# Will this change to a Trainium2 kernel pass its check?

The kernel runs 3 model parts in a row (stable3, qwenmoe, mobilellm) on the 8 cores of one Trainium2 chip. It is written with Tile and Bass and kept as a source tree under src/, which a build step joins into one file. The check builds it, runs it in the instruction-level simulator with the race detector on, and compares the outputs with a reference. The source before the change passes.

## The change

~~~diff
--- a/src/mobilellm/attend.py
+++ b/src/mobilellm/attend.py
@@ -35,7 +35,7 @@
         queries.values(kit, tokens_rooted)
         scored = softmax.scores(kit, ready)
         kit.fill.take(3)
-        kit.fill.warm(ROT, 3)
+        kit.fill.warm(ROT, 2)
         shown = softmax.turn(kit, *softmax.probabilities(kit, scored, rooted))
         names = ("gq", "stat", "v_new", "qt", "turn", "sparse", "kt", "p", "fix", "pb", "pt", "dg", "pn", "mt", "tab16", "tab32", "minus_half")
         mixed = mix(kit, shown)
--- a/src/schedule.py
+++ b/src/schedule.py
@@ -23,8 +23,8 @@
             + b[2:3] + mobilellm_config.loads_out(ins) + b[3:] + stable3_rest.loads(ins) + mobilellm_config.loads_mlp(ins))
 def frees(names):
     first = [n for n in names if n.startswith("st_") and n != "st_rest" or n.startswith(("qw_gate", "qw_up"))]
-    return first + ["qw_down_a0", "qw_down_a1", "qw_down_a2", "qw_down_a3", "qw_down_a3t", "mo_qkv", "mo_k0", "mo_k1", "qw_down_b00", "qw_down_b01", "qw_down_b10", "mo_v0", "mo_v1",
-                    "qw_down_b11", "qw_down_b20", "qw_down_b21", "qw_down_b30", "mo_o", "qw_down_b31", "st_rest", "mo_gate", "mo_up", "mo_down"]
+    return first + ["qw_down_a0", "qw_down_a1", "qw_down_a2", "qw_down_a3", "qw_down_a3t", "mo_k0", "mo_qkv", "mo_k1", "qw_down_b00", "qw_down_b01", "qw_down_b10", "mo_v0", "mo_v1",
+                    "qw_down_b11", "qw_down_b20", "qw_down_b21", "mo_o", "qw_down_b30", "qw_down_b31", "st_rest", "mo_gate", "mo_up", "mo_down"]
 def run(tc, ins, outs):
     kit = Kit(tc, ins, outs)
     mem = kit.mem = Arena(kit.nc)
@@ -49,22 +49,22 @@
     nc, outs = kit.nc, kit.outs
     kit.fill = Fill(kit)
     qwenmoe.second_half(kit)
-    filled(kit, "y1", 0, warm=(2, 8))
+    keys.run(kit, 0)
+    filled(kit, "y1", 0, warm=(2, 4))
     project.run(kit, "st_rest")
     x.at("qkv parts").sequences_to_owners(mem["gq"], mem["pq"])
     x.at("second parts").halves_to_owners(mem["gots"], mem["part_a1"])
-    keys.run(kit, 0)
     keys.run(kit, 1)
-    filled(kit, "qkv", 6, warm=(2, 4))
+    filled(kit, "qkv", 6, warm=(2, 2))
     attend.run(kit, "mo_down")
     x.at("mix").slots_to_all(mem["mt_all"], mem["mt"][:].rearrange("p k t -> p (k t)"))
-    filled(kit, "mix", 13)
+    filled(kit, "mix", 10)
+    outputs.mine(kit, "y1r", ("gotf", "gots"), 1)
     out.run(kit)
     x.at("h4").slots_to_all(mem["h4r"], mem["rows4"][:])
     x.at("h4 sums").row_to_all(mem["ss_all"], mem["ss_row"])
-    outputs.mine(kit, "y1r", ("gotf", "gots"), 1)
     x.at("early rows").to_rank0([p for h in range(2) for p in mine_pieces(mem["out1"][48 * h:48 * h + 48], mem["y1r"][:, h, :], MINE)])
-    filled(kit, "h4", 11, "bo", warm=(2, 2))
+    filled(kit, "h4", 14, "bo", warm=(2, 2))
     x.at("rest parts").rows_to_owners((mem["got2"][:], mem["part_b"][:]), (mem["got_o"][:], mem["part_o"][:]))
     mlp.run(kit)
     x.at("mlp parts").halves_to_owners(mem["got4"], mem["part4"])
~~~

## Review

The change reorders names in frees, moves keys.run(kit, 0) and outputs.mine earlier, and alters the fill and warm counts. This read asks how src/schedule.py orders the phases and uses the list of frees.

~~~text
$ cat -n src/schedule.py | sed -n '1,80p'
1	from concourse.engine_type import EngineType
2	from src.common import consts, outputs, vectors
3	from src.common.arena import Arena
4	from src.common.exchange import Exchange, mine_pieces, row_pieces
5	from src.common.kit import Kit
6	from src.common.lines import Line, section
7	from src.common.stream import Stream
8	from src.mobilellm import attend, finish, keys, mlp, out, project
9	from src.mobilellm import config as mobilellm_config
10	from src.mobilellm.config import MINE
11	from src.qwenmoe import config as qwenmoe_config
12	from src.qwenmoe import head
13	from src.qwenmoe import layer as qwenmoe
14	from src.qwenmoe.fill import Fill
15	from src.stable3 import config as stable3_config
16	from src.stable3 import layer as stable3
17	from src.stable3 import rest as stable3_rest
18	def loads(ins):
19	    past = [*mobilellm_config.loads_past(ins, "k"), *mobilellm_config.loads_past(ins, "v")]
20	    into, a, b = qwenmoe_config.loads_in(ins), qwenmoe_config.loads_down(ins, "a"), qwenmoe_config.loads_down(ins, "b")
21	    return (stable3_config.loads(ins) + into[:12] + a[:2] + into[12:] + a[2:]
22	            + mobilellm_config.loads_project(ins) + [past[0], b[0], past[1], b[1], *past[2:]]
23	            + b[2:3] + mobilellm_config.loads_out(ins) + b[3:] + stable3_rest.loads(ins) + mobilellm_config.loads_mlp(ins))
24	def frees(names):
25	    first = [n for n in names if n.startswith("st_") and n != "st_rest" or n.startswith(("qw_gate", "qw_up"))]
26	    return first + ["qw_down_a0", "qw_down_a1", "qw_down_a2", "qw_down_a3", "qw_down_a3t", "mo_qkv", "mo_k0", "mo_k1", "qw_down_b00", "qw_down_b01", "qw_down_b10", "mo_v0", "mo_v1",
27	                    "qw_down_b11", "qw_down_b20", "qw_down_b21", "qw_down_b30", "mo_o", "qw_down_b31", "st_rest", "mo_gate", "mo_up", "mo_down"]
28	def run(tc, ins, outs):
29	    kit = Kit(tc, ins, outs)
30	    mem = kit.mem = Arena(kit.nc)
31	    kit.lines = {name: Line(tc, name) for name in ("xin", "vin", "small", "place", "pe", "act", "dve", "pool")}
32	    with mem.stack, tc.manual_schedule(engines={EngineType.Pool, EngineType.SP}), Exchange(kit) as x:
33	        stream = loads(ins)
34	        kit.stream = Stream(kit, stream, frees([ld.name for ld in stream]))
35	        consts.embed(kit)
36	        first_layer(kit, mem, x)
37	        second_layer(kit, mem, x)
38	        third_layer(kit, mem, x)
39	def first_layer(kit, mem, x):
40	    stable3.run(kit, "qw_up31")
41	    x.at("y0 parts").rows_to_owners((mem["got1"][:], mem["part1"][:]))
42	def second_layer(kit, mem, x):
43	    vectors.spread(kit)
44	    head.run(kit)
45	    x.at("y0").owned_to_all([mem[name] for name in qwenmoe_config.ROWS], mem["y0"], 512)
46	    qwenmoe.run(kit, "mo_v1")
47	    x.at("y1 parts").halves_to_owners(mem["gotf"], mem["part_a0"], hold=True)
48	def third_layer(kit, mem, x):
49	    nc, outs = kit.nc, kit.outs
50	    kit.fill = Fill(kit)
51	    qwenmoe.second_half(kit)
52	    filled(kit, "y1", 0, warm=(2, 8))
53	    project.run(kit, "st_rest")
54	    x.at("qkv parts").sequences_to_owners(mem["gq"], mem["pq"])
55	    x.at("second parts").halves_to_owners(mem["gots"], mem["part_a1"])
56	    keys.run(kit, 0)
57	    keys.run(kit, 1)
58	    filled(kit, "qkv", 6, warm=(2, 4))
59	    attend.run(kit, "mo_down")
60	    x.at("mix").slots_to_all(mem["mt_all"], mem["mt"][:].rearrange("p k t -> p (k t)"))
61	    filled(kit, "mix", 13)
62	    out.run(kit)
63	    x.at("h4").slots_to_all(mem["h4r"], mem["rows4"][:])
64	    x.at("h4 sums").row_to_all(mem["ss_all"], mem["ss_row"])
65	    outputs.mine(kit, "y1r", ("gotf", "gots"), 1)
66	    x.at("early rows").to_rank0([p for h in range(2) for p in mine_pieces(mem["out1"][48 * h:48 * h + 48], mem["y1r"][:, h, :], MINE)])
67	    filled(kit, "h4", 11, "bo", warm=(2, 2))
68	    x.at("rest parts").rows_to_owners((mem["got2"][:], mem["part_b"][:]), (mem["got_o"][:], mem["part_o"][:]))
69	    mlp.run(kit)
70	    x.at("mlp parts").halves_to_owners(mem["got4"], mem["part4"])
71	    for rows in (slice(0, 48), slice(48, 96)):
72	        nc.sync.dma_start(out=outs[1][rows, 0:1152], in_=mem["out1"][rows])
73	    for n, name in enumerate(qwenmoe_config.ROWS):
74	        nc.sync.dma_start(out=outs[0][:, 512 * n:512 * n + 512], in_=mem[name][:])
75	    outputs.rows(kit, "y1b", "got2", 0, 2, 448, 6, "dve")
76	    outputs.rows(kit, "y0r", "got_o", 0, 1, 512, 7, "act")
77	    filled(kit, "parts", 0, warm=(1, 5))
78	    x.at("rest rows").to_rank0(row_pieces(mem["out1b"], mem["y1b"], 2, 448) + row_pieces(mem["out0b"], mem["y0r"], 1, 512))
79	    finish.run(kit)
80	    x.at("y2 rows").to_rank0(mine_pieces(mem["out2"], mem["y2"], MINE))
~~~

The third layer, which holds the changed calls, starts at line 48, and the list of frees goes to Stream at line 34. This read asks how Stream places the loads and uses frees.

~~~text
$ cat -n src/common/stream.py | sed -n '1,80p'
1	from dataclasses import dataclass, field
2	from src.common.arena import RING, size_of
3	from src.common.kit import BF16
4	from src.common.lines import Line
5	SEMS = 8
6	def columns(dst, src, count):
7	    n = dst.shape[2] // count
8	    return [(dst[:, :, n * i:n * i + n], src[:, :, n * i:n * i + n]) for i in range(count)]
9	def by_port(dst, src, count=4):
10	    return [(dst[r:128:count], src[r:128:count]) for r in range(count)]
11	@dataclass
12	class Load:
13	    name: str
14	    shape: list
15	    pieces: object
16	    tensor: object = None
17	    ready: int = 0
18	    line: object = None
19	    after: int = 0
20	    dmas: list = field(default_factory=list)
21	class Stream:
22	    def __init__(self, kit, loads, frees):
23	        self.kit, self.loads, self.issued, self.frees, self.released = kit, loads, 0, frees, 0
24	        assert sorted(frees) == sorted(ld.name for ld in loads)
25	        self.by_name = {ld.name: ld for ld in loads}
26	        self.lines = [Line(kit.tc, f"load{i}") for i in range(SEMS)]
27	        for line in self.lines:
28	            kit.lines[line.name] = line
29	        self.freed = kit.lines["freed"] = Line(kit.tc, "freed")
30	        self.plan()
31	    def plan(self):
32	        at, spans, counts = 0, [], [0] * SEMS
33	        for i, ld in enumerate(self.loads):
34	            n = size_of(ld.shape, BF16)
35	            if at + n > RING:
36	                at = 0
37	            ld.tensor = self.kit.mem.put(f"w{i}", ld.shape, BF16, self.kit.mem.ring_at + at)
38	            ld.after = max([0] + [self.count_of(self.loads[k].name) for k, (a, b) in enumerate(spans) if a < at + n and at < b])
39	            spans.append((at, at + n))
40	            at += n
41	            ld.line, ld.dmas = self.lines[i % SEMS], ld.pieces(ld.tensor)
42	            counts[i % SEMS] += 16 * len(ld.dmas)
43	            ld.ready = counts[i % SEMS]
44	        for i in range(1, len(self.loads)):
45	            self.loads[i].after = max(self.loads[i].after, self.loads[i - 1].after)
46	    def issue(self, upto, hold=None):
47	        sync = self.kit.nc.sync
48	        for line, count in hold or ():
49	            line.wait(sync, count)
50	        last = self.loads.index(self.by_name[upto])
51	        while self.issued <= last:
52	            ld = self.loads[self.issued]
53	            if ld.after:
54	                self.freed.wait(sync, ld.after)
55	            if self.issued >= SEMS:
56	                ld.line.wait(sync, self.loads[self.issued - SEMS].ready)
57	            for dst, src in ld.dmas:
58	                count = ld.line.inc(sync.dma_start(out=dst, in_=src), 16)
59	            assert count == ld.ready
60	            self.issued += 1
61	    def wait(self, engine, name):
62	        ld = self.by_name[name]
63	        if ld.ready > ld.line.entry:
64	            ld.line.wait(engine, ld.ready)
65	        self.read.add(name)
66	        return ld.tensor
67	    def free(self, inst, name):
68	        assert self.frees[self.released] == name, (name, self.frees[self.released])
69	        self.released += 1
70	        self.freed.inc(inst)
71	    def count_of(self, name):
72	        return self.frees.index(name) + 1
73	    def begin(self):
74	        self.first, self.read = (self.released, self.issued), set()
75	    def ends(self, sec):
76	        for i in range(self.first[0], self.released):
77	            sec.ends(self.freed, i + 1, self.by_name[self.frees[i]].tensor)
78	        for ld in self.loads[self.first[1]:self.issued]:
79	            if ld.name not in self.frees[:self.released]:
80	                sec.ends(ld.line, ld.ready, ld.tensor)
~~~

Stream.free asserts that releases follow frees, and loads wait on freed counts (lines 38, 54, 68). The diff moves outputs.mine and keys.run(kit, 0) within the third layer. This read asks which tiles and lines src/mobilellm/keys.py uses and waits on.

~~~text
$ cat -n src/mobilellm/keys.py | sed -n '1,80p'
1	from src.common.evacuate import deal, ends
2	from src.common.kit import BF16
3	from src.common.lines import section
4	from src.mobilellm.config import E, KEY_FLIP, NEW, PARTS
5	BANK = 5
6	def run(kit, part):
7	    nc, mem, pe, stream = kit.nc, kit.mem, kit.lines["pe"], kit.stream
8	    begin, count, load = sum(PARTS["k"][:part]), PARTS["k"][part], f"mo_k{part}"
9	    with section(kit, f"mo_keys{part}") as sec:
10	        raw, shown = stream.wait(nc.tensor, load), []
11	        for n, first in enumerate(range(0, count, BANK)):
12	            m = min(BANK, count - first)
13	            ps = mem.bank[KEY_FLIP[part][n]][:].bitcast(BF16)
14	            for i in range(first, first + m):
15	                for half in range(2):
16	                    at = 192 * (i - first) + 96 * half
17	                    for g in range(2):
18	                        op = nc.tensor.transpose(ps[64 * g:64 * g + 64, at:at + 96], raw[:, 2 * i + g, E * half:E * half + E],
19	                                                 kit.c16["ident"][:96, 0:96], tile_position=(0, 64 * g))
20	            if first + m == count:
21	                stream.free(op, load)
22	                done = (kit.lines["freed"], stream.count_of(load))
23	            else:
24	                done = (pe, pe.inc(op))
25	            src = ps[:, 0:192 * m].rearrange("p (i h s) -> p i h s", i=m, h=2)
26	            dst = mem["kt"][:, begin + first:begin + first + m, 0:2 * (NEW + 1)].rearrange("p i (h s) -> p i h s", h=2)[:, :, :, 0:NEW]
27	            shown += deal(kit, [(*done, dst, src)], ("dve", "act")[n])
28	        ends(sec, shown, mem["kt"], mem["tab16"], *(mem.bank[b] for b in KEY_FLIP[part]))
~~~

keys.py frees mo_k0 at line 21 and writes kt through banks in KEY_FLIP, raising bank, order and wait hazards. The Stream file showed that the order of frees decides both the assertion and the load waits. This read asks how Fill takes work and in what order it releases the qw_down_b loads.

~~~text
$ cat -n src/qwenmoe/fill.py | sed -n '1,80p'
1	from src.common.evacuate import deal
2	from src.common.products import along
3	from src.common.warm import warm
4	from src.qwenmoe import down
5	from src.qwenmoe.config import A, B, DOWN_B, EXPERTS, HID
6	from src.stable3 import rest as stable3_rest
7	ORDER = (*(f"qw_down_b{e}{i}" for e in range(EXPERTS) for i in range(len(B))), "st_rest")
8	SUMS = {f"qw_down_b{EXPERTS - 1}0": 0, f"qw_down_b{EXPERTS - 1}1": 1, "st_rest": 2}
9	class Fill:
10	    def __init__(self, kit):
11	        self.kit, self.steps, self.done, self.shown, self.touched = kit, [], {}, None, {}
12	        banks = [f"bank{b}" for b in DOWN_B]
13	        for what in ORDER:
14	            if what == "qw_down_b20":
15	                self.steps.append((("place", "y0", *banks), None, lambda: down.seed(kit)))
16	            if what == "st_rest":
17	                for i in range(8):
18	                    names = (f"bank{stable3_rest.BANK}", *(("hid1",) if i else ("x_all", "tab16")))
19	                    self.steps.append((names, what if i == 7 else None, lambda i=i: stable3_rest.step(kit, i)))
20	                continue
21	            e, i = int(what[-2]), int(what[-1])
22	            for m in range(3):
23	                self.steps.append((("hid2", banks[i]), what if m == 2 else None, lambda e=e, m=m, i=i: self.product(e, m, i)))
24	    def product(self, e, m, i):
25	        kit, (_, width) = self.kit, B[i]
26	        w = kit.stream.wait(kit.nc.tensor, f"qw_down_b{e}{i}")
27	        [mm] = along(kit, [kit.mem.bank[DOWN_B[i]][:96, 0:width]], kit.mem["hid2"][:HID[m], 3 * e + m, :], [w[:HID[m], m, :]],
28	                     e == m == 0, e == EXPERTS - 1 and m == 2)
29	        return mm
30	    def take(self, count):
31	        kit, names = self.kit, set()
32	        for touched, freed, step in self.steps[:count]:
33	            mm = step()
34	            names |= {*touched}
35	            if freed:
36	                kit.stream.free(mm, freed)
37	                self.done[SUMS.get(freed)] = (kit.lines["freed"], kit.stream.count_of(freed))
38	        steps, self.steps = self.steps[:count], self.steps[count:]
39	        if steps:
40	            self.shown = (kit.lines["freed"], kit.stream.count_of(freed)) if freed else (kit.lines["pe"], kit.lines["pe"].inc(mm))
41	            self.touched |= dict.fromkeys(names, self.shown)
42	    def store(self, what):
43	        mem = self.kit.mem
44	        if what == "b":
45	            jobs = [(*self.done[i], mem["part_b"][:, a - A:a - A + width], mem.bank[b][:96, 0:width]) for i, ((a, width), b) in enumerate(zip(B, DOWN_B))]
46	            banks, shown = DOWN_B, deal(self.kit, jobs, "act dve")
47	        else:
48	            banks, shown = (stable3_rest.BANK,), deal(self.kit, [(*self.done[2], mem["part_o"][:], mem.bank[stable3_rest.BANK][:96, :])], "act")
49	        for b, at in zip(banks, shown):
50	            self.touched[f"bank{b}", at[0]] = self.touched[f"part_{what}", at[0]] = at
51	    def warm(self, bank, count):
52	        at = (self.kit.lines["pe"], self.kit.lines["pe"].inc(warm(self.kit, bank, count)))
53	        self.touched |= dict.fromkeys((f"bank{bank}", "y0", "tab16"), at)
54	    def ends(self, sec):
55	        for name, (line, count) in self.touched.items():
56	            name = name[0] if isinstance(name, tuple) else name
57	            sec.ends(line, count, self.kit.mem.bank[int(name[4:])] if name.startswith("bank") else self.kit.mem[name])
58	        self.touched = {}
~~~

The schedule passed takes and warm counts to a function named filled. This read asks how its definition uses them.

~~~text
$ cat -n src/schedule.py | sed -n '80,110p'
80	    x.at("y2 rows").to_rank0(mine_pieces(mem["out2"], mem["y2"], MINE))
81	    nc.sync.dma_start(out=outs[1][:, 1152:], in_=mem["out1b"][:])
82	    nc.sync.dma_start(out=outs[0][:, 2048:], in_=mem["out0b"][:])
83	    nc.sync.dma_start(out=outs[2][:, :], in_=mem["out2"][:])
84	def filled(kit, name, steps, stores=(), warm=None):
85	    with section(kit, f"fill_{name}") as sec:
86	        kit.fill.take(steps)
87	        for store in stores:
88	            kit.fill.store(store)
89	        if warm:
90	            kit.fill.warm(*warm)
91	        kit.fill.ends(sec)
~~~

The keys file took PARTS and KEY_FLIP from the configuration. This read asks for the banks.

~~~text
$ cat -n src/mobilellm/config.py | sed -n '1,80p'
1	from src.common.stream import Load
2	D, MINE = 1152, 144
3	SEQ, GROUPS, HEADS, E = 6, 6, 3, 64
4	HEADS_ALL = GROUPS * HEADS
5	PAIRS = SEQ * GROUPS // 2
6	BAND = 5
7	PITCH = 38
8	KEYS = 193
9	NEW = 96
10	TILES = 9
11	def row_of(i):
12	    return 32 * (i // BAND) + 6 * (i % BAND)
13	HID = 3
14	ROWS_MINE = [(0, 128), (128, 16)]
15	PROJECT = (0, 1, 2)
16	UPPER = 64
17	SUMS = 960
18	LOWER = 962
19	PQ_AT = (0, LOWER, 384, LOWER + 384, 768, LOWER + 768)
20	XT, SQ = 3, 3
21	KEY_FLIP = ((0, 1), (3, 4))
22	PARTS = {"k": (10, 8), "v": (9, 9)}
23	V, SS, FLIP, ROT, SCORES, MIX, PN, ROWS = 1, 2, 4, 7, 0, 2, 1, 3
24	def both(ap):
25	    return ap[:, 0:128].rearrange("p (i t) -> p i t", i=2)[:, :, 0:48]
26	def loads_project(ins):
27	    return [Load("mo_qkv", [128, 1920], lambda t: pieces_project(ins, t, 0))]
28	def pieces_project(ins, t, i):
29	    (first, rows), out, at = ROWS_MINE[i], [], 0
30	    for name, width in (("q", D), ("k", 384), ("v", 384)):
31	        out.append((t[:rows, at:at + width], ins[f"mobilellm_w_{name}"][first:first + rows, :]))
32	        at += width
33	    return out
34	def loads_past(ins, name):
35	    src, out, first = ins[f"mobilellm_{name}_past"].rearrange("b g (p h) e -> p (b g) (h e)", h=2), [], 0
36	    for n, pairs in enumerate(PARTS[name]):
37	        out.append(Load(f"mo_{name}{n}", [96, 2 * pairs, 128], lambda t, first=first, step=pairs:
38	                        [(t[:, i:i + step], src[:, first + i:first + i + step]) for i in (0, step)]))
39	        first += 2 * pairs
40	    return out
41	def loads_out(ins):
42	    src = ins["mobilellm_w_o"].rearrange("(k p) n -> p k n", p=E)
43	    return [Load("mo_o", [E, 2 * TILES, MINE], lambda t: [(t[:], src)])]
44	def loads_mlp(ins):
45	    out = []
46	    for name in ("gate", "up"):
47	        w = ins[f"mobilellm_w_{name}"].rearrange("(p k) n -> p (k n)", p=128)
48	        out.append(Load(f"mo_{name}", [128, TILES * 384], lambda t, w=w: [(t[:], w)]))
49	    wd = ins["mobilellm_w_down"].rearrange("(k p) n -> p k n", p=128)
50	    return out + [Load("mo_down", [128, HID, D], lambda t: [(t[:], wd)])]
~~~

The moved outputs.mine call takes y1r, gotf and gots. This read asks which lines it waits on.

~~~text
$ cat -n src/common/outputs.py | sed -n '1,80p'
1	from src.common.evacuate import deal, ends
2	from src.common.lines import section
3	from src.common.products import fold
4	def rows(kit, name, got, first, blocks, width, bank, engine):
5	    mem, pe = kit.mem, kit.lines["pe"]
6	    with section(kit, f"rows_{name}") as sec:
7	        ps = mem.bank[bank]
8	        mm = fold(kit, ps, kit.c16["fold12"][:96, :], [mem[got][:, first + width * n:first + width * n + width] for n in range(blocks)], width)
9	        shown = deal(kit, [(pe, pe.inc(mm), mem[name][:], ps[:32 * blocks, 0:width])], engine)
10	        ends(sec, shown, mem[name], mem[got], mem["tab16"], ps)
11	def mine(kit, name, gots, bank):
12	    mem, pe = kit.mem, kit.lines["pe"]
13	    with section(kit, f"rows_{name}") as sec:
14	        for n, got in enumerate(gots):
15	            for r in range(4):
16	                mm = kit.nc.tensor.matmul(mem.bank[bank][:48, 144 * n:144 * n + 144], lhsT=kit.c16["twice48"][:96, :], rhs=mem[got][:, r, :],
17	                                          start=n == r == 0, stop=r == 3, skip_group_check=True)
18	        shown = deal(kit, [(pe, pe.inc(mm), mem[name][:].rearrange("p n f -> p (n f)"), mem.bank[bank][:48, 0:144 * len(gots)])])
19	        ends(sec, shown, mem[name], *(mem[got] for got in gots), mem["tab16"], mem.bank[bank])
~~~

Steps number 24 products, one seed and eight rest: 33; new takes 6+3+10+14 equal 33, if attend takes 3. Hazards: release order, PE order, banks 0/1/7, bank 1 for y1r. How does attend.py use them?

~~~text
$ cat -n src/mobilellm/attend.py | sed -n '1,60p'
1	from src.common.evacuate import deal, ends
2	from src.common.lines import section
3	from src.mobilellm import queries, softmax
4	from src.mobilellm.config import E, FLIP, MIX, PARTS, PN, ROT, ROWS, SCORES, SEQ, SS, V, row_of
5	def mix(kit, shown):
6	    nc, mem, stream = kit.nc, kit.mem, kit.stream
7	    shown[0][0].wait(nc.tensor, shown[0][1])
8	    ps, first = mem.bank[MIX], 0
9	    for n, pairs in enumerate(PARTS["v"]):
10	        v = stream.wait(nc.tensor, f"mo_v{n}")
11	        for k, g, s in ((k, g, s) for k in range(pairs) for g in range(2) for s in range(2)):
12	            i = first + k
13	            mm = nc.tensor.matmul(ps[64 * g:64 * g + 64, 3 * i:3 * i + 3], lhsT=v[:, 2 * k + g, E * s:E * s + E],
14	                                  rhs=mem["pt"][:, s, row_of(i) + 3 * g:row_of(i) + 3 * g + 3], start=i == 0 and s == 0, stop=False,
15	                                  skip_group_check=True, tile_position=(0, 64 * g))
16	        first += pairs
17	        if n == 0:
18	            stream.free(mm, "mo_v0")
19	    shown[1][0].wait(nc.tensor, shown[1][1])
20	    pn = mem["pn"][:, 0:108].rearrange("c (b g h) -> c g b h", b=SEQ, g=6)
21	    cols = ps[:, 0:54].rearrange("p (b m h) -> p m b h", b=SEQ, m=3)
22	    for n in range(6):
23	        m, g = divmod(n, 2)
24	        mm = nc.tensor.matmul(cols[64 * g:64 * g + 64, m], lhsT=mem["v_new"][:SEQ, E * n:E * n + E], rhs=pn[:, n], start=False, stop=n >= 4,
25	                              skip_group_check=True, tile_position=(0, 64 * g))
26	    stream.free(mm, "mo_v1")
27	    cols = ps[:, 0:54].rearrange("p (b m h) -> p m h b", b=SEQ, m=3)
28	    heads = mem["mt"][:].rearrange("p (m g h) b -> p m g h b", m=3, g=2)
29	    done = (kit.lines["freed"], stream.count_of("mo_v1"))
30	    return deal(kit, [(*done, heads[:, :, g], cols[64 * g:64 * g + 64]) for g in range(2)])
31	def run(kit, upto):
32	    mem = kit.mem
33	    with section(kit, "mo_attend") as sec:
34	        ready, rooted, tokens_rooted = queries.rotate(kit, *queries.add(kit))
35	        queries.values(kit, tokens_rooted)
36	        scored = softmax.scores(kit, ready)
37	        kit.fill.take(3)
38	        kit.fill.warm(ROT, 3)
39	        shown = softmax.turn(kit, *softmax.probabilities(kit, scored, rooted))
40	        names = ("gq", "stat", "v_new", "qt", "turn", "sparse", "kt", "p", "fix", "pb", "pt", "dg", "pn", "mt", "tab16", "tab32", "minus_half")
41	        mixed = mix(kit, shown)
42	        kit.stream.issue(upto, hold=mixed)
43	        kit.fill.ends(sec)
44	        ends(sec, mixed, *(mem[t] for t in names), *(mem.bank[b] for b in {V, SS, FLIP, ROT, SCORES, MIX, PN, ROWS}))
~~~

attend.py line 37 confirms a take of 3, so 33 takes equal 33 steps, and lines 18 and 26 free mo_v0 and mo_v1 after qw_down_b10. The schedule passes st_rest to project.run. This read asks what that section waits for and frees, now that mo_k0 is freed before it.

~~~text
$ cat -n src/mobilellm/project.py | sed -n '1,70p'
1	from src.common.evacuate import deal, ends
2	from src.common.kit import ALU, F32
3	from src.common.lines import section
4	from src.common.products import along
5	from src.mobilellm.config import D, PROJECT, ROWS_MINE, SQ, SUMS, UPPER, XT, both
6	def added(kit):
7	    mem, mm = kit.mem, None
8	    for i, (first, rows) in enumerate(ROWS_MINE):
9	        for r in range(4):
10	            mm = kit.nc.tensor.matmul(mem.bank[XT][:rows, 64 * i:64 * i + 48], lhsT=mem["gotf"][:, r, first:first + rows],
11	                                      rhs=kit.c16["twice48"][:96, :], start=r == 0, stop=r == 3)
12	    return mm
13	def features(kit):
14	    nc, mem, pe, dve = kit.nc, kit.mem, kit.lines["pe"], kit.lines["dve"]
15	    xg, sq, xt = mem["xg"], mem["sq3"], mem["xt"]
16	    sums = both(mem.bank[XT])
17	    pe.wait(nc.vector, pe.inc(added(kit)))
18	    gain = mem["ga"][:].rearrange("p (i o) -> p i o", o=1).broadcast_to([128, 2, 48])
19	    scaled = dve.inc(nc.vector.tensor_tensor(out=xg[:], in0=sums, in1=gain, op=ALU.mult))
20	    dve.wait(nc.vector, dve.inc(nc.vector.tensor_copy(out=xt[:], in_=sums)))
21	    return scaled, dve.inc(nc.vector.tensor_tensor(out=sq[:], in0=xt[:], in1=xt[:], op=ALU.mult))
22	def products(kit, scaled, squared):
23	    nc, mem, pe, dve, stream = kit.nc, kit.mem, kit.lines["pe"], kit.lines["dve"], kit.stream
24	    w = [stream.wait(nc.tensor, "mo_qkv"), mem["qkv_tail"]]
25	    dve.wait(nc.tensor, scaled)
26	    done = []
27	    for c, b in enumerate(PROJECT):
28	        for i, (first, rows) in enumerate(ROWS_MINE):
29	            width = 384 if c < 2 else 192
30	            for g in range(2):
31	                at = 768 * c + width * g
32	                rhs = w[i][:rows, at:at + width]
33	                if at < D:
34	                    rhs = rhs.rearrange("p (g h e) -> p h g e", g=2, h=3)
35	                mm = nc.tensor.matmul(mem.bank[b][UPPER * g:UPPER * g + 48, 0:width], lhsT=mem["xg"][:rows, i, :], rhs=rhs, start=i == 0, stop=i == 1,
36	                                      skip_group_check=True, tile_position=(0, UPPER * g))
37	        done.append((pe, pe.inc(mm)) if c < 2 else (kit.lines["freed"], stream.count_of("mo_qkv")))
38	    stream.free(mm, "mo_qkv")
39	    dve.wait(nc.tensor, squared)
40	    for i, (first, rows) in enumerate(ROWS_MINE):
41	        mms = along(kit, [mem.bank[SQ][:48, 0:1]], mem["sq3"][:rows, i, :], [kit.c32["ones"][:rows, 0:1]], i == 0, i == 1)
42	    return done, (pe, pe.inc(mms[-1]))
43	def run(kit, upto):
44	    mem = kit.mem
45	    pq = mem["pq"]
46	    with section(kit, "mo_project") as sec:
47	        scaled, squared = features(kit)
48	        done, sums = products(kit, scaled, squared)
49	        jobs = [(*at, pq[:, 384 * c:384 * c + width], mem.bank[b][:112, 0:width]) for c, (at, b, width) in enumerate(zip(done, PROJECT, (384, 384, 192)))]
50	        shown = deal(kit, [*jobs[:2], jobs[2], (*sums, pq[:48, SUMS:SUMS + 2].bitcast(F32), mem.bank[SQ][:48, 0:1])])
51	        kit.stream.issue(upto, hold=shown)
52	        ends(sec, shown, *(mem[t] for t in ("gotf", "xg", "xt", "sq3", "pq", "ga", "qkv_tail", "tab16", "tab32")),
53	             *(mem.bank[b] for b in (*PROJECT, XT)))
~~~

Fill takes A, B and DOWN_B from the qwenmoe configuration. This read asks for A, B and for the DOWN_B banks.

~~~text
$ cat -n src/qwenmoe/config.py | sed -n '1,80p'
1	from src.common.stream import Load, columns
2	D, F = 2048, 352
3	EXPERTS = 4
4	J = 4
5	TILES = 16
6	SHORT = 12
7	CHUNKS = TILES // J
8	HID = [128, 128, 96]
9	FOLD = (0, 1)
10	TURNS = (2, 3, 6, 7)
11	SCALE = 7
12	GATE, UP = (0, 2), (1, 3)
13	HALVES = 2
14	STEP = CHUNKS // HALVES
15	A = 1152
16	B = [(1152, 448), (1600, 448)]
17	DOWN_A, DOWN_B = ((4, 5), (6, 7)), (5, 6)
18	ROWS = ("y0_0", "y0_1", "y0_2", "y0_3")
19	def matrix(ins, name, e):
20	    return ins[f"qwenmoe_w_{name}"][e] if e < 3 else ins[f"qwenmoe_w_s{name[0]}"]
21	def loads_in(ins):
22	    out = []
23	    for e in range(EXPERTS):
24	        for name in ("gate", "up"):
25	            w = matrix(ins, name, e).rearrange("(c p j) n -> p c (j n)", p=128, j=J)
26	            for h in range(HALVES):
27	                src = w[:, STEP * h:STEP * h + STEP]
28	                out.append(Load(f"qw_{name}{e}{h}", [128, STEP, J * F], lambda t, src=src, n=2 if len(out) < SHORT else 1: columns(t[:], src, n)))
29	    return out
30	def loads_down(ins, part):
31	    out = []
32	    for e, i, (first, width) in ((e, i, block) for e in range(EXPERTS) for i, block in enumerate(B if part == "b" else [(0, A)])):
33	        w, name = matrix(ins, "down", e)[:, first:first + width], f"qw_down_{part}{e}"
34	        main, tail = w[0:256].rearrange("(k p) n -> p k n", p=128), w[256:352]
35	        if part == "a" and e == EXPERTS - 1:
36	            out.append(Load(name, [128, 2, A], lambda t, main=main: [(t[:], main)]))
37	            out.append(Load(f"{name}t", [96, A], lambda t, tail=tail: [(t[:], tail)]))
38	            continue
39	        out.append(Load(name + (f"{i}" if part == "b" else ""), [128, 3, width], lambda t, main=main, tail=tail: [(t[:, 0:2, :], main), (t[:96, 2, :], tail)]))
40	    return out
~~~

Fill runs stable3 rest steps up to st_rest. This read asks for its bank.

~~~text
$ cat -n src/stable3/rest.py | sed -n '1,50p'
1	from src.common.products import along
2	from src.common.stream import Load, columns
3	from src.stable3.config import HID, MAIN
4	BANK = 7
5	def loads(ins):
6	    wd = ins["stable3_w_down"]
7	    src = wd[0:768, MAIN:].rearrange("(k p) n -> p k n", p=128)
8	    return [Load("st_rest", [128, 7, 512], lambda t: columns(t[:, 0:6, :], src, 2) + [(t[:96, 6, :], wd[768:864, MAIN:])])]
9	def step(kit, i):
10	    mem, ps = kit.mem, kit.mem.bank[BANK][:96, :]
11	    w = kit.stream.wait(kit.nc.tensor, "st_rest")
12	    if i == 0:
13	        return along(kit, [ps], kit.c16["eighth"][:96, 0:96], [mem["x_all"][:, MAIN:]], True, False)[0]
14	    return along(kit, [ps], mem["hid1"][:HID[i - 1], i - 1, :], [w[:HID[i - 1], i - 1, :]], False, i == 7)[0]
~~~

The moved outputs.mine now comes just before mobilellm out.run. This read asks which tiles and banks out.py uses, and where it frees mo_o.

~~~text
$ cat -n src/mobilellm/out.py | sed -n '1,60p'
1	from src.common.kit import ACT, ALU, BF16
2	from src.common.lines import section
3	from src.mobilellm.config import HEADS_ALL, MINE, ROWS_MINE, SEQ, both
4	OUT, SUM, ROWS = 3, 4, 1
5	def run(kit):
6	    nc, mem, stream = kit.nc, kit.mem, kit.stream
7	    pe, act, dve, freed = (kit.lines[n] for n in ("pe", "act", "dve", "freed"))
8	    x2, pay, sq = mem["x2"], mem["pay"], mem["sq4"]
9	    mix = mem["mt_all"][:].rearrange("p r (k b) -> p k r b", b=SEQ)
10	    with section(kit, "mo_out") as sec:
11	        w = stream.wait(nc.tensor, "mo_o")
12	        for i, (first, rows) in enumerate(ROWS_MINE):
13	            for k in range(HEADS_ALL):
14	                mm = nc.tensor.matmul(mem.bank[OUT][:rows, 64 * i:64 * i + 48], lhsT=w[:, k, first:first + rows], rhs=mix[:, k],
15	                                      start=k == 0, stop=k == HEADS_ALL - 1)
16	        stream.free(mm, "mo_o")
17	        freed.wait(nc.vector, stream.count_of("mo_o"))
18	        added = dve.inc(nc.vector.tensor_tensor(out=pay[:], in0=both(mem.bank[OUT]), in1=mem["xt"][:], op=ALU.add))
19	        for eng in (nc.scalar, nc.tensor):
20	            dve.wait(eng, added)
21	        squared = act.inc(nc.scalar.activation(out=sq[:], in_=pay[:], func=ACT.Square))
22	        turned = mem.bank[ROWS][:].bitcast(BF16)[:48, 0:MINE]
23	        for i, (first, rows) in enumerate(ROWS_MINE):
24	            op = nc.tensor.transpose(turned[:, first:first + rows], pay[:rows, i, :], kit.c16["ident"][:rows, 0:rows])
25	        pe.wait(nc.vector, pe.inc(op))
26	        paid = dve.inc(nc.vector.tensor_copy(out=mem["rows4"][:], in_=turned))
27	        act.wait(nc.tensor, squared)
28	        for i, (first, rows) in enumerate(ROWS_MINE):
29	            mm = nc.tensor.matmul(mem.bank[SUM][0:1, 0:48], lhsT=kit.c16["ones"][:rows, 0:1], rhs=sq[:rows, i, :], start=i == 0, stop=i == 1)
30	        pe.wait(nc.vector, pe.inc(mm))
31	        summed = dve.inc(nc.vector.tensor_copy(out=mem["ss_row"][:], in_=mem.bank[SUM][0:1, 0:48]))
32	        done = dve.inc(nc.vector.tensor_tensor(out=x2[:], in0=both(mem.bank[OUT]), in1=mem["xt"][:], op=ALU.add))
33	        sec.ends(dve, paid, mem["rows4"])
34	        sec.ends(dve, summed, mem["ss_row"])
35	        for name in ("mt_all", "xt", "x2", "pay", "sq4", "tab16"):
36	            sec.ends(dve, done, mem[name])
37	        for b in (OUT, SUM, ROWS):
38	            sec.ends(dve, done, mem.bank[b])
~~~

out.py frees mo_o at line 16 and uses bank 1 for ROWS. Does each hazard close?

## Verdict

1. Altered: keys.run(kit, 0) precedes project, outputs.mine precedes out.run, three fill steps move from mix to h4, three warms shrink and two pairs of frees swap.
2. Release order (stream.py 68): takes 0, 6, 3, 10, 14 equal the 33 steps of fill.py. Step 19 ends qw_down_b21, then out.py 16 frees mo_o, then qw_down_b30. mo_k0 precedes mo_qkv. Both match frees.
3. Banks: mo_keys0 uses 0 and 1, y1 warm 2, project 0 to 3. Each section ends its banks. Fill accumulates in 5 and 6; rest starts bank 7 after attend's warm.
4. y1r takes bank 1 between PN in attend and ROWS in out; attend.py 44 and outputs.py 19 end it. gots is announced before the mix send, so no cycle is seen.
5. store("b") waits for freed counts taken in the same h4 section.
6. Weightiest: the order of releases and counts across sections. It holds. Scheduler internals and stable3 bodies were not read in full; a failure there is unlikely.

Forecast: passes.

## The check

~~~text
tile_stack_stable3_qwenmoe_mobilellm.py: 41 modules, 1518 lines
Relative error of output 0 in the simulator: 3.066e-03
Relative error of output 1 in the simulator: 4.715e-03
Relative error of output 2 in the simulator: 6.252e-03
1 passed
~~~

## What the pass rests on

The changed kernel passed with relative errors of 3.066e-03, 4.715e-03 and 6.252e-03. keys.py 21 releases mo_k0 before project.py 38 releases mo_qkv, and count_of turns the position of a name in frees into a count to wait for. Does the build refuse the kernel if only mo_k0 and mo_qkv swap back in that list?

The order of names in frees matches the order in which PE releases loads. It gives count_of its values and guards the waits of copies and of load reuse. With mo_qkv back ahead of mo_k0, mo_keys0 still runs first, so stream.free in keys.py line 21 presents mo_k0 where the list holds mo_qkv. The assertion in stream.py line 68 should stop the build with that pair of names, before any core runs. Without that assertion the copy of bank 1 would wait for a release that mo_project makes later.

~~~diff
--- a/src/schedule.py
+++ b/src/schedule.py
@@ -23,7 +23,7 @@
             + b[2:3] + mobilellm_config.loads_out(ins) + b[3:] + stable3_rest.loads(ins) + mobilellm_config.loads_mlp(ins))
 def frees(names):
     first = [n for n in names if n.startswith("st_") and n != "st_rest" or n.startswith(("qw_gate", "qw_up"))]
-    return first + ["qw_down_a0", "qw_down_a1", "qw_down_a2", "qw_down_a3", "qw_down_a3t", "mo_k0", "mo_qkv", "mo_k1", "qw_down_b00", "qw_down_b01", "qw_down_b10", "mo_v0", "mo_v1",
+    return first + ["qw_down_a0", "qw_down_a1", "qw_down_a2", "qw_down_a3", "qw_down_a3t", "mo_qkv", "mo_k0", "mo_k1", "qw_down_b00", "qw_down_b01", "qw_down_b10", "mo_v0", "mo_v1",
                     "qw_down_b11", "qw_down_b20", "qw_down_b21", "mo_o", "qw_down_b30", "qw_down_b31", "st_rest", "mo_gate", "mo_up", "mo_down"]
 def run(tc, ins, outs):
     kit = Kit(tc, ins, outs)
~~~

Likely refused: the build should raise AssertionError from stream.py line 68 with the pair ('mo_k0', 'mo_qkv') while mo_keys0 is traced, and the simulator should never start.

~~~text
tile_stack_stable3_qwenmoe_mobilellm.py: 41 modules, 1518 lines
src/main.py:6: in tile_stack_stable3_qwenmoe_mobilellm_kernel
src/schedule.py:38: in schedule__run
src/schedule.py:52: in schedule__third_layer
src/mobilellm/keys.py:21: in mobilellm_keys__run
src/common/stream.py:68: in free
E   AssertionError: ('mo_k0', 'mo_qkv')
1 failed
~~~

## Why

In the changed src/schedule.py, keys.run(kit, 0) runs before project.run, and frees lists mo_k0 before mo_qkv. The mix fill ends with qw_down_b21, out.run then frees mo_o, and the h4 fill starts with qw_down_b30; frees has that order too. Stream.free in src/common/stream.py compares each release with the list, and count_of turns list positions into counts on the semaphore freed. With only mo_qkv put back ahead of mo_k0, the build stopped at line 68 with AssertionError: ('mo_k0', 'mo_qkv'). That run isolates this one pair; no run isolates the mo_o swap, the shared banks or the earlier outputs.mine. In these runs, the kernels that passed released loads in the order of frees, and the one whose list differed was refused.

Read before the verdict: src/schedule.py:1-80, src/common/stream.py:1-80, src/mobilellm/keys.py:1-80, src/qwenmoe/fill.py:1-80, src/schedule.py:80-110, src/mobilellm/config.py:1-80, src/common/outputs.py:1-80, src/mobilellm/attend.py:1-60, src/mobilellm/project.py:1-70, src/qwenmoe/config.py:1-80, src/stable3/rest.py:1-50, src/mobilellm/out.py:1-60.
